# Will this change to a Trainium2 kernel pass its check?

The kernel runs 3 model parts in a row (persimmon, moonl, qwen317) on the 8 cores of one Trainium2 chip. It is written with Tile and Bass and kept as a source tree under src/, which a build step joins into one file. The check builds it, runs it in the instruction-level simulator with the race detector on, and compares the outputs with a reference. The source before the change passes.

## The change

~~~diff
--- a/src/persimmon/middle.py
+++ b/src/persimmon/middle.py
@@ -13,7 +13,7 @@
     received = [getattr(m, f"recv{3 * half + j}") for j in range(3)]
     job.touch(res, rows, m.room2, m.ones, m.bias_rows)
     hold(job.pe, job.bias_row_marks[0], job.ones_ready)
-    hold(dve, own)
+    hold(dve, *own)
     bias = m.ones[0:1, :], m.bias_rows[0:1, :]
     marks, read = fold(job, received, ROWS, WIDTH, banks, rows, res, bias)
     hold(dve, *marks)
--- a/src/persimmon/norm_in.py
+++ b/src/persimmon/norm_in.py
@@ -4,39 +4,43 @@
 from src.common.order import hold
 from src.persimmon.config import BLOCKS, EPS
 Op, Act = mybir.AluOpType, mybir.ActivationFunctionType
-ROWS = 96
+ROWS = 48
+ON_ACT = (2, 5, 8, 11, 14)
 def columns(job):
     m = job.mem
     job.touch(m.norm_cols16, m.norm_cols)
     hold(job.dve, *job.norm_cols_marks)
     job.norm_cols_ready = job.V.tick(job.dve.tensor_copy(m.norm_cols[:], m.norm_cols16[:]))
-def norm_rows(job, arrived):
-    m, dve, x = job.mem, job.dve, job.mem.own_x
-    job.touch(x, m.room)
+def norm_half(job, half, arrived):
+    m, dve = job.mem, job.dve
+    x, out = getattr(m, f"rows{half}"), getattr(m, f"normed{half}")
+    job.touch(x, out, m.room)
     hold(dve, *arrived)
     parts = [x[:, 512 * i : 512 * i + 512] for i in range(4)]
     mean, scale, ready = layer_stats(job, parts, EPS, m.room[:ROWS, :])
     hold(dve, ready)
-    return job.V.tick(dve.tensor_scalar(x[:], x[:], mean, scale, Op.subtract, Op.mult))
-def flip(job, normed, banks):
+    return job.V.tick(dve.tensor_scalar(out[:], x[:], mean, scale, Op.subtract, Op.mult))
+def flip_half(job, half, normed, banks):
     m = job.mem
-    job.touch(m.own_x, m.norm_cols)
+    src, out = getattr(m, f"normed{half}"), getattr(m, f"flipped{half}")
+    job.touch(src, m.norm_cols)
     hold(job.dve, job.norm_cols_ready)
     hold(job.act, job.norm_cols_ready)
-    block = lambda k: m.own_x[:].rearrange("p (c k) -> p k c", k=BLOCKS)[:, k, :]
+    block = lambda k: src[:].rearrange("p (c k) -> p k c", k=BLOCKS)[:, k, :]
     gain, bias = (lambda k: m.norm_cols[:, 0, k : k + 1]), (lambda k: m.norm_cols[:, 1, k : k + 1])
-    marks, _ = flip_rows(job, block, ROWS, BLOCKS, banks, m.own_xT, gain, bias, (normed,))
-    job.result([m.own_xT], marks)
-def arrange(job):
+    marks, _ = flip_rows(job, block, ROWS, BLOCKS, banks, out, gain, bias, (normed,))
+    job.result([out], marks)
+def arrange(job, half):
     m, marks = job.mem, []
+    src = getattr(m, f"first{half}")
     job.touch(m.hT)
     for k in range(BLOCKS):
-        dst = m.hT[:, k, :].rearrange("p (t r i) -> p r t i", t=6, r=8)
-        part = m.first[:, :, k, :].rearrange("p r (t i) -> p r t i", i=16)
-        if k % 3 == 2:
+        dst = m.hT[:, k, 384 * half : 384 * half + 384].rearrange("p (t r i) -> p r t i", t=3, r=8)
+        part = src[:, :, k, :].rearrange("p r (t i) -> p r t i", i=16)
+        if k in ON_ACT:
             marks.append(job.A.tick(job.act.activation(dst, part, Act.Copy)))
         else:
             marks.append(job.V.tick(job.dve.tensor_copy(dst, part)))
-    job.result([m.first], marks[-2:])
+    job.result([src], [marks[-1], marks[-2]])
     return marks
 
--- a/src/persimmon/opening.py
+++ b/src/persimmon/opening.py
@@ -8,11 +8,12 @@
     def __init__(self, job):
         m = self.mem = job.mem
         self.job = job
-        job.touch(m.own_x)
-        batches = [Batch(job, engine, f"own_rows_{n}") for engine, n in ((job.sp, "sp"), (job.act, "act"))]
-        for t in range(6):
-            plan.load_own_rows(job, m.own_x[16 * t : 16 * t + 16, :], t, batches[t % 2])
-        self.own = [b.landed() for b in batches]
+        job.touch(m.rows0, m.rows1)
+        batches = [Batch(job, engine, f"own_rows{half}") for half, engine in enumerate((job.sp, job.act))]
+        for j in range(3):
+            for half, batch in enumerate(batches):
+                plan.load_own_rows(job, half, j, batch)
+        self.own = [[b.landed()] for b in batches]
         plan.load_inputs(job)
         tables.build(job)
         self.rows = Batch(job, job.act, "rows_landed")
@@ -20,31 +21,28 @@
         job.act.preload_act_table_set("natural_log_exp_and_others")
         norms.constants(job)
         job.v_marks, job.qkT_marks = [None] * 6, [None] * 6
-        self.rotation, self.sets, self.full = Rotation(job), {}, {}
-    def norm(self):
+        self.rotation, self.sets, self.full, self.flipped = Rotation(job), {}, {}, {}
+    def norm(self, half):
         job, m = self.job, self.mem
-        normed = norm_in.norm_rows(job, self.own)
-        norm_in.columns(job)
-        norm_in.flip(job, normed, m.banks[6:8])
+        normed = norm_in.norm_half(job, half, self.own[half])
+        if not half:
+            norm_in.columns(job)
+        job.pe_ready = job.tables_ready
+        norm_in.flip_half(job, half, normed, m.banks[4:6] if half else m.banks[6:8])
     def spread(self, vectors):
         tables.vectors(self.job, vectors)
         spread_rows(self.job, self.rows.landed(), self.mem.banks[2:4])
         turn_tables(self.job)
-    def arrange(self):
-        job, m = self.job, self.mem
-        self.flipped = norm_in.arrange(job)
-        plan.load_weights(job, self.flipped[-2:])
-        plan.load_bias_rows(job)
-        job.touch(m.rows0, m.rows1)
-        batch = Batch(job, job.sp, "own_rows_again")
-        for t in range(6):
-            rows = (m.rows0, m.rows1)[t // 3]
-            plan.load_own_rows(job, rows[16 * (t % 3) : 16 * (t % 3) + 16, :], t, batch)
-        self.own = batch.landed()
+    def arrange(self, half):
+        marks = norm_in.arrange(self.job, half)
+        if half:
+            plan.load_weights(self.job, marks[-2:])
+            plan.load_bias_rows(self.job)
+        self.flipped.update(dict.fromkeys(range(3 * half, 3 * half + 3), marks))
     def banks(self, t):
         return (self.mem.banks[7], self.mem.banks[6]) if t == 5 else (self.mem.banks[t % 3], self.mem.banks[3 + t % 3])
     def all(self, t):
-        self.full[t] = project(self.job, t, self.flipped, *self.banks(t))
+        self.full[t] = project(self.job, t, self.flipped[t], *self.banks(t))
     def begin(self, t):
         self.sets[t] = self.rotation.begin(t, self.full[t], *self.banks(t))
     def finish(self, t):
@@ -54,6 +52,8 @@
     def projections(self, tiles):
         for t in tiles:
             self.all(t)
+            if t == 1:
+                self.arrange(1)
             self.begin(t)
             if t:
                 self.finish(t - 1)
--- a/src/persimmon/plan.py
+++ b/src/persimmon/plan.py
@@ -10,7 +10,8 @@
 VECTORS = [f"persimmon_{n}" for n in ("g_m", "b_m", "b_up")]
 def place(mem):
     put = mem.place
-    put("first", (128, 8, 16, 96), BF16, 0, (0, 0))
+    put("first0", (128, 8, 16, 48), BF16, 0, (0, 0))
+    put("first1", (128, 8, 16, 48), BF16, 12288, (0, 0))
     put("gathered0", (128, 8, 16, 48), BF16, 24576, (1, 4))
     put("gathered1", (128, 8, 16, 48), BF16, 36864, (1, 4))
     put("hT", (128, 16, 768), BF16, 24576, (0, 0))
@@ -20,7 +21,7 @@
     put("wup", (128, 16, 1024), BF16, 73728, (0, 4))
     put("wdn", (128, 8, 2048), BF16, 106496, (0, 6))
     put("wo", (128, 2, 2048), BF16, 139264, (0, 2))
-    put("qkT", (128, 4, 768), BF16, 147456, (0, 2))
+    put("qkT", (128, 4, 768), BF16, 147456, (1, 2))
     put("v", (128, 6, 256), BF16, 153600, (0, 2))
     put("hidT", (128, 8, 6, 128), BF16, 139264, (3, 6))
     for i in range(2):
@@ -32,14 +33,14 @@
         put(f"qk_sums{i}", (128, 16), F32, 192256 + 64 * i, (0, 0))
     put("turn_a", (128, 6, 2, 64), F32, 186112, (0, 0))
     put("turn_b", (128, 6, 2, 32), F32, 189184, (0, 0))
-    put("angles", (128, 2, 6, 16), BF16, 211104, (0, 0))
+    put("angles", (128, 2, 6, 16), BF16, 177792, (0, 0))
     put("head_gain", (128, 2, 64), F32, 183744, (0, 0))
     put("small_rows", (1, 896), BF16, 184256, (0, 0))
-    put("norm_cols16", (128, 2, 16), BF16, 192384, (0, 0))
-    put("norm_cols", (128, 2, 16), F32, 192448, (0, 0))
+    put("norm_cols16", (128, 2, 16), BF16, 179968, (0, 0))
+    put("norm_cols", (128, 2, 16), F32, 180032, (0, 0))
     put("qkv_bias", (128, 768), BF16, 190720, (0, 0))
-    put("own_x", (96, 2048), BF16, 173056, (0, 0))
-    put("own_xT", (128, 16, 96), BF16, 177152, (0, 0))
+    put("normed0", (48, 2048), BF16, 147456, (0, 0))
+    put("normed1", (48, 2048), BF16, 173056, (0, 0))
     put("table32", (128, 560), F32, 181248, (0, 0))
     put("vec_rows", (128, 128), BF16, 183488, (0, 0))
     put("res0", (48, 2048), F32, 156672, (1, 5))
@@ -49,8 +50,8 @@
     attend.place(mem, "p_", 173056, (1, 2))
     for i in range(3):
         put(f"send{i}", (128, 2048), BF16, 181248 + 4096 * i, (1, 11))
-    put("flipped0", (128, 16, 48), BF16, 193536, (1, 4))
-    put("flipped1", (128, 16, 48), BF16, 195072, (1, 4))
+    put("flipped0", (128, 16, 48), BF16, 193536, (0, 4))
+    put("flipped1", (128, 16, 48), BF16, 195072, (0, 4))
     put("rows0", (48, 2048), BF16, 196608, (0, 11))
     put("rows1", (48, 2048), BF16, 200704, (0, 11))
     for t in range(6):
@@ -91,9 +92,10 @@
     job.wup_marks = [load(m.wup[:, 4 * k : 4 * k + 4, :], wup[:, 4 * k : 4 * k + 4, :]) for k in range(4)]
     wdn = ins["persimmon_w_down"].rearrange("(k p) c -> p k c", p=128)
     job.wdn_marks = [load(m.wdn[:, 2 * k : 2 * k + 2, :], wdn[:, 2 * k : 2 * k + 2, :]) for k in range(4)]
-def load_own_rows(job, dst, t, batch):
-    first = job.rank if batch.engine is job.sp else job.rank_on_act
-    batch.load(dst, job.ins["persimmon_x"][bass.ds(first * 16 + 128 * t, 16), :])
+def load_own_rows(job, half, j, batch):
+    rows, first = getattr(job.mem, f"rows{half}"), job.rank if batch.engine is job.sp else job.rank_on_act
+    row = first * 16 + 128 * (3 * half + j)
+    batch.load(rows[16 * j : 16 * j + 16, :], job.ins["persimmon_x"][bass.ds(row, 16), :])
 def load_bias_rows(job):
     job.touch(job.mem.bias_rows)
     job.bias_row_marks = []
--- a/src/schedule.py
+++ b/src/schedule.py
@@ -26,19 +26,18 @@
     return lambda tile: getattr(job.mem, f"send{tile % 3}")
 def persimmon_opening(job):
     m, x = job.mem, job.exchange
-    with x.block([m.first[:]], sends=1):
+    with x.block([m.first0[:], m.first1[:]], sends=2):
         with job.section():
             opening = p_opening.Opening(job)
-            opening.norm()
-        x.gather(m.first[:], m.own_xT[:])
+            opening.norm(0)
+        x.gather(m.first0[:], m.flipped0[:])
+        with job.section():
+            opening.norm(1)
+        x.gather(m.first1[:], m.flipped1[:])
     with job.section():
         opening.spread(p_plan.VECTORS + m_plan.VECTORS + q_plan.VECTORS)
-        opening.arrange()
-        opening.projections(range(2))
-    return opening
-def persimmon_projections(job, opening):
-    with job.section():
-        opening.projections(range(2, 5))
+        opening.arrange(0)
+        opening.projections(range(5))
         steps = p_attention.begin(job).tiles(range(6), sender(job))
         advance(steps, 2)
         opening.all(5)
@@ -53,17 +52,16 @@
         advance(steps, 1)
         opening.flip(5, 7)
         opening.close(7)
-    return steps
-def persimmon_attention_up(job, opening):
+    return opening.own, steps
+def persimmon_attention_up(job, own, steps):
     m, x = job.mem, job.exchange
     received = numbered(m, "recv", range(6))
-    own, steps = opening.own, persimmon_projections(job, opening)
     if True:
         for t in range(6):
             if t == 4:
                 with job.section():
                     advance(steps, 1)
-                    normed = p_middle.norm_rows(job, 0, own, m.ring(0, 1, 7))
+                    normed = p_middle.norm_rows(job, 0, own[0], m.ring(0, 1, 7))
                     p_middle.flip_half(job, 0, normed, (m.banks[0], m.banks[1]))
                 x.gather(m.gathered0[:], m.flipped0[:])
             with job.section():
@@ -74,7 +72,7 @@
         up = p_mlp.Up(job)
         with job.section():
             up.blocks(0, range(0, 1))
-            normed = p_middle.norm_rows(job, 1, own, m.ring(6, 7))
+            normed = p_middle.norm_rows(job, 1, own[1], m.ring(6, 7))
             up.blocks(0, range(1, 4))
             p_middle.flip_half(job, 1, normed, (m.banks[4], m.banks[5]))
         x.gather(m.gathered1[:], m.flipped1[:])
@@ -233,9 +231,9 @@
     gathers = [m.gathered0, m.gathered1, m.tokens0, m.tokens1, m.latent0, m.latent1]
     pages = numbered(m, "page", range(6)) + numbered(m, "leaf", range(5))
     with job.tc.manual_schedule():
-        opening = persimmon_opening(job)
+        own, steps = persimmon_opening(job)
         with x.block([t[:] for t in numbered(m, "recv", range(6)) + gathers + pages], sends=35):
-            persimmon_attention_up(job, opening)
+            persimmon_attention_up(job, own, steps)
             gate_up = moonl_attention(job, *persimmon_down_moonl_entry(job))
             moonl_down_qwen317(job, gate_up)
             with job.tc.If(job.rank < 1):
~~~

## Review

Nothing has been printed yet beyond the change itself, which splits the first gather into two halves and moves several tiles in src/persimmon/plan.py. This look opens that file: which tiles lie at which byte offsets, and what do the two trailing numbers of each placement name?

~~~text
$ cat -n src/persimmon/plan.py | sed -n '1,75p'
1	import concourse.bass as bass
2	from src.common import attend
3	from src.common.arena import BF16, F32
4	EIGHT = ("core_a", "core_b", "hbm")
5	SHARDS = {
6	    **{f"persimmon_w_{n}": (None, EIGHT) for n in ("q", "k", "v", "up")},
7	    **{f"persimmon_b_{n}": (EIGHT,) for n in ("q", "k", "v", "up")},
8	    **{f"persimmon_w_{n}": (EIGHT, None) for n in ("o", "down")},
9	}
10	VECTORS = [f"persimmon_{n}" for n in ("g_m", "b_m", "b_up")]
11	def place(mem):
12	    put = mem.place
13	    put("first", (128, 8, 16, 96), BF16, 0, (0, 0))
14	    put("gathered0", (128, 8, 16, 48), BF16, 24576, (1, 4))
15	    put("gathered1", (128, 8, 16, 48), BF16, 36864, (1, 4))
16	    put("hT", (128, 16, 768), BF16, 24576, (0, 0))
17	    for i in range(6):
18	        put(f"recv{i}", (128, 2048), BF16, 4096 * i, (1, 11))
19	    put("wqkv", (128, 3, 16, 256), BF16, 49152, (0, 0))
20	    put("wup", (128, 16, 1024), BF16, 73728, (0, 4))
21	    put("wdn", (128, 8, 2048), BF16, 106496, (0, 6))
22	    put("wo", (128, 2, 2048), BF16, 139264, (0, 2))
23	    put("qkT", (128, 4, 768), BF16, 147456, (0, 2))
24	    put("v", (128, 6, 256), BF16, 153600, (0, 2))
25	    put("hidT", (128, 8, 6, 128), BF16, 139264, (3, 6))
26	    for i in range(2):
27	        put(f"qk{i}", (128, 8, 64), F32, 156672 + 2048 * i, (0, 0))
28	        put(f"turned{i}", (128, 8, 64), F32, 160768 + 2048 * i, (0, 0))
29	        put(f"squares{i}", (128, 8, 64), F32, 164864 + 2048 * i, (0, 0))
30	        put(f"crossed{i}", (128, 8, 32), F32, 168960 + 1024 * i, (0, 0))
31	        put(f"qkr{i}", (128, 512), BF16, 171008 + 1024 * i, (0, 0))
32	        put(f"qk_sums{i}", (128, 16), F32, 192256 + 64 * i, (0, 0))
33	    put("turn_a", (128, 6, 2, 64), F32, 186112, (0, 0))
34	    put("turn_b", (128, 6, 2, 32), F32, 189184, (0, 0))
35	    put("angles", (128, 2, 6, 16), BF16, 211104, (0, 0))
36	    put("head_gain", (128, 2, 64), F32, 183744, (0, 0))
37	    put("small_rows", (1, 896), BF16, 184256, (0, 0))
38	    put("norm_cols16", (128, 2, 16), BF16, 192384, (0, 0))
39	    put("norm_cols", (128, 2, 16), F32, 192448, (0, 0))
40	    put("qkv_bias", (128, 768), BF16, 190720, (0, 0))
41	    put("own_x", (96, 2048), BF16, 173056, (0, 0))
42	    put("own_xT", (128, 16, 96), BF16, 177152, (0, 0))
43	    put("table32", (128, 560), F32, 181248, (0, 0))
44	    put("vec_rows", (128, 128), BF16, 183488, (0, 0))
45	    put("res0", (48, 2048), F32, 156672, (1, 5))
46	    put("res1", (48, 2048), F32, 164864, (1, 7))
47	    for i in range(2):
48	        put(f"relu{i}", (128, 384), F32, 151552 + 1536 * i, (3, 4))
49	    attend.place(mem, "p_", 173056, (1, 2))
50	    for i in range(3):
51	        put(f"send{i}", (128, 2048), BF16, 181248 + 4096 * i, (1, 11))
52	    put("flipped0", (128, 16, 48), BF16, 193536, (1, 4))
53	    put("flipped1", (128, 16, 48), BF16, 195072, (1, 4))
54	    put("rows0", (48, 2048), BF16, 196608, (0, 11))
55	    put("rows1", (48, 2048), BF16, 200704, (0, 11))
56	    for t in range(6):
57	        put(f"page{t}", (128, 2048), BF16, 49152 + 4096 * t, (9, 9))
58	    put("table16", (128, 560), BF16, 204800, (0, 11))
59	    put("vec_cols", (128, 128), F32, 205920, (0, 11))
60	    put("bias_rows", (33, 2048), BF16, 206432, (0, 7))
61	    put("ones", (33, 128), BF16, 211776, (0, 7))
62	    put("room", (128, 32), F32, 210528, (0, 11))
63	    put("room2", (128, 32), F32, 210656, (0, 11))
64	    put("eps", (128, 2), F32, 210784, (0, 11))
65	def load_inputs(job):
66	    m, ins, load = job.mem, job.ins, job.stream.load
67	    job.touch(m.wqkv, m.norm_cols16)
68	    cols = ((j, ins[f"persimmon_{n}"].rearrange("(p k) -> p k", k=16)) for j, n in enumerate(("g_a", "b_a")))
69	    job.norm_cols_marks = [load(m.norm_cols16[:, j, :], src) for j, src in cols]
70	    job.wqkv_marks = [[], []]
71	    for part in range(2):
72	        for j, n in enumerate("qkv"):
73	            w = ins[f"persimmon_w_{n}"].rearrange("(p k) c -> p k c", k=16)
74	            ks = slice(8 * part, 8 * part + 8)
75	            job.wqkv_marks[part].append(load(m.wqkv[:, j, ks, :], w[:, ks, :]))
~~~

The placements show byte offsets and a pair that is likely a first and last phase; qkr1 ends at 173056, where the new normed1 starts, and the p_ tiles are placed from 173056 on. This look lists the source files: in which of them is the arena defined?

~~~text
$ wc -l src/*
    1 src/NAME
  206 src/build.py
   33 src/common/arena.py
  129 src/common/attend.py
   43 src/common/exchange.py
   26 src/common/flip.py
   21 src/common/fold.py
   34 src/common/job.py
   22 src/common/norms.py
   24 src/common/order.py
   21 src/common/products.py
   21 src/common/stream.py
   48 src/common/tables.py
    7 src/common/warm.py
    9 src/main.py
   36 src/moonl/attention.py
    9 src/moonl/config.py
   62 src/moonl/enter.py
   13 src/moonl/middle.py
   41 src/moonl/mlp.py
  100 src/moonl/plan.py
  108 src/moonl/project.py
   13 src/moonl/tail.py
   26 src/persimmon/attention.py
    7 src/persimmon/config.py
   32 src/persimmon/middle.py
   41 src/persimmon/mlp.py
   41 src/persimmon/norm_in.py
   64 src/persimmon/opening.py
  102 src/persimmon/plan.py
   14 src/persimmon/qkv.py
   92 src/persimmon/rotate.py
   17 src/persimmon/tail.py
   70 src/qwen317/attend.py
    5 src/qwen317/config.py
   41 src/qwen317/enter.py
   16 src/qwen317/finish.py
   67 src/qwen317/plan.py
   42 src/qwen317/prepare.py
   34 src/qwen317/project.py
  243 src/schedule.py
 1981 total
~~~

The diff moves angles, norm_cols16 and norm_cols to other bytes and adds normed0 and normed1; qkT stays at 147456 and only its phases change. This look opens src/common/arena.py, which line 3 of plan.py imports: does the arena check overlaps by bytes and phases?

~~~text
$ cat -n src/common/arena.py | sed -n '1,80p'
1	from concourse import mybir
2	from src.common.order import Ring
3	F32, BF16 = mybir.dt.float32, mybir.dt.bfloat16
4	SIZE = {F32: 4, BF16: 2}
5	BASE = 16512
6	BYTES = 212736
7	class Bank:
8	    def __init__(self, pair, half):
9	        self.pair = pair
10	        self.f32 = pair[:, 512 * half : 512 * half + 512]
11	        self.b16 = self.f32.bitcast(BF16)
12	        self.free = None
13	class Arena:
14	    def __init__(self, nc):
15	        self.nc, self.placed, self.mem = nc, [], {}
16	        self.slab = nc.alloc_sbuf_tensor("slab", [128, BYTES], mybir.dt.uint8)
17	        self.pairs = [nc.alloc_psum_tensor(f"pair{i}", [128, 1024], F32) for i in range(4)]
18	        self.banks = [Bank(self.pairs[i // 2], i % 2) for i in range(8)]
19	    def place(self, name, shape, dtype, at, phases):
20	        size = SIZE[dtype]
21	        for n in shape[1:]:
22	            size *= n
23	        assert at % 32 == 0 and at + size <= BYTES, (name, at, size)
24	        for other, lo, hi, first, last in self.placed:
25	            apart = at >= hi or lo >= at + size or phases[0] > last or first > phases[1]
26	            assert apart, f"{name} at {at}+{size} meets {other} at {lo}..{hi}"
27	        self.placed.append((name, at, at + size, *phases))
28	        self.mem[name] = self.nc.alloc_sbuf_tensor_at(name, list(shape), dtype, offset=BASE + at)
29	        return self.mem[name]
30	    def __getattr__(self, name):
31	        return self.__dict__["mem"][name]
32	    def ring(self, *numbers):
33	        return Ring(self.banks[i] for i in numbers)
~~~

Lines 19 to 27 of src/common/arena.py assert that tiles sharing bytes have separate phase ranges, so every moved tile must be measured; touch is not defined there. This look opens src/common/job.py: what do touch, result and section do to order accesses to shared bytes?

~~~text
$ cat -n src/common/job.py | sed -n '1,34p'
1	from contextlib import contextmanager
2	from src.common.arena import Arena
3	from src.common.exchange import Exchange
4	from src.common.order import Clock, hold
5	from src.common.stream import Stream
6	class Job:
7	    def __init__(self, tc, ins, outs):
8	        self.tc, self.nc, self.ins, self.outs = tc, tc.nc, ins, outs
9	        nc = tc.nc
10	        self.pe, self.dve, self.act, self.pool, self.sp = nc.tensor, nc.vector, nc.scalar, nc.gpsimd, nc.sync
11	        self.P, self.V, self.A, self.G = (Clock(tc, f"{n}_count") for n in ("pe", "dve", "act", "pool"))
12	        self.mem = Arena(nc)
13	        self.early, self.late = tc.alloc_semaphore("section_open"), tc.alloc_semaphore("section_result")
14	        self.stream = Stream(self, depth=12)
15	        self.exchange = Exchange(self)
16	        self.rank, self.rank_on_act = self.sp.partition_id(), self.act.partition_id()
17	        self.done, self.results = None, []
18	    @contextmanager
19	    def section(self):
20	        self.done, self.results = {(self.early, 1): [], (self.late, 1): []}, []
21	        with self.tc.tile_critical(done=self.done):
22	            self.pe.nop().then_inc(self.early, 1)
23	            yield
24	            hold(self.pool, *self.results)
25	            self.pool.nop().then_inc(self.late, 1)
26	        self.done = None
27	    def touch(self, *tensors):
28	        listed = self.done[self.early, 1]
29	        for t in tensors:
30	            if all(t.name != x.name for x in listed):
31	                listed.append(t[:])
32	    def result(self, tensors, marks):
33	        self.done[self.late, 1] += [t[:] for t in tensors]
34	        self.results += marks
~~~

Lines 18 to 34 of src/common/job.py show that touched tiles are tied to an early increment on PE and results to a late increment on Pool, inside tile_critical. This look opens the old src/persimmon/opening.py: what does the opening build before the norm?

~~~text
$ cat -n src/persimmon/opening.py | sed -n '1,64p'
1	from src.common import norms, tables
2	from src.common.stream import Batch
3	from src.persimmon import norm_in, plan
4	from src.persimmon.qkv import project
5	from src.persimmon.rotate import Rotation, spread_rows
6	from src.persimmon.rotate import tables as turn_tables
7	class Opening:
8	    def __init__(self, job):
9	        m = self.mem = job.mem
10	        self.job = job
11	        job.touch(m.own_x)
12	        batches = [Batch(job, engine, f"own_rows_{n}") for engine, n in ((job.sp, "sp"), (job.act, "act"))]
13	        for t in range(6):
14	            plan.load_own_rows(job, m.own_x[16 * t : 16 * t + 16, :], t, batches[t % 2])
15	        self.own = [b.landed() for b in batches]
16	        plan.load_inputs(job)
17	        tables.build(job)
18	        self.rows = Batch(job, job.act, "rows_landed")
19	        plan.load_rows(job, self.rows)
20	        job.act.preload_act_table_set("natural_log_exp_and_others")
21	        norms.constants(job)
22	        job.v_marks, job.qkT_marks = [None] * 6, [None] * 6
23	        self.rotation, self.sets, self.full = Rotation(job), {}, {}
24	    def norm(self):
25	        job, m = self.job, self.mem
26	        normed = norm_in.norm_rows(job, self.own)
27	        norm_in.columns(job)
28	        norm_in.flip(job, normed, m.banks[6:8])
29	    def spread(self, vectors):
30	        tables.vectors(self.job, vectors)
31	        spread_rows(self.job, self.rows.landed(), self.mem.banks[2:4])
32	        turn_tables(self.job)
33	    def arrange(self):
34	        job, m = self.job, self.mem
35	        self.flipped = norm_in.arrange(job)
36	        plan.load_weights(job, self.flipped[-2:])
37	        plan.load_bias_rows(job)
38	        job.touch(m.rows0, m.rows1)
39	        batch = Batch(job, job.sp, "own_rows_again")
40	        for t in range(6):
41	            rows = (m.rows0, m.rows1)[t // 3]
42	            plan.load_own_rows(job, rows[16 * (t % 3) : 16 * (t % 3) + 16, :], t, batch)
43	        self.own = batch.landed()
44	    def banks(self, t):
45	        return (self.mem.banks[7], self.mem.banks[6]) if t == 5 else (self.mem.banks[t % 3], self.mem.banks[3 + t % 3])
46	    def all(self, t):
47	        self.full[t] = project(self.job, t, self.flipped, *self.banks(t))
48	    def begin(self, t):
49	        self.sets[t] = self.rotation.begin(t, self.full[t], *self.banks(t))
50	    def finish(self, t):
51	        self.rotation.finish(self.sets[t])
52	    def flip(self, t, bank):
53	        self.rotation.flip(t, self.sets[t], self.mem.banks[bank])
54	    def projections(self, tiles):
55	        for t in tiles:
56	            self.all(t)
57	            self.begin(t)
58	            if t:
59	                self.finish(t - 1)
60	            if t > 1:
61	                self.flip(t - 2, 6 + t % 2)
62	    def close(self, bank):
63	        tables.columns(self.job, self.mem.banks[bank])
64	        self.job.result([self.mem.hT], [self.sets[5].flipped])
~~~

The opening builds tables before the norm. Open hazards: p_ tiles over angles, norm_cols and normed1, qkT over normed0, a second write of flipped0 over a gather read. Which p_ bytes does attend.py show?

~~~text
$ cat -n src/common/attend.py | sed -n '1,70p'
1	from concourse import mybir
2	from src.common.arena import BF16, F32
3	from src.common.order import Ring, Slot, hold
4	from src.common.warm import keep
5	Op, Act = mybir.AluOpType, mybir.ActivationFunctionType
6	AX = mybir.AxisListType
7	def place(mem, prefix, at, phases):
8	    for i in range(2):
9	        mem.place(f"{prefix}probs{i}", (128, 768), BF16, at + 1536 * i, phases)
10	        mem.place(f"{prefix}probsT{i}", (128, 768), BF16, at + 3072 + 1536 * i, phases)
11	        mem.place(f"{prefix}mixT{i}", (128, 256), BF16, at + 6144 + 512 * i, phases)
12	    mem.place(f"{prefix}soft_room", (128, 8), F32, at + 7168, phases)
13	def advance(steps, n):
14	    for _ in range(n):
15	        assert next(steps) is None
16	def finish(steps):
17	    while (done := next(steps)) is None:
18	        pass
19	    return done
20	class Unit:
21	    def __init__(self, tile, head):
22	        self.tile, self.head, self.keys = tile, head, 128 * (tile + 1)
23	class Attention:
24	    def __init__(self, job, view):
25	        m = job.mem
26	        self.job, self.view = job, view
27	        self.score_banks = Ring([m.banks[0:2], m.banks[2:4]])
28	        self.flip_banks, self.mix_bank = m.ring(4, 5), m.banks[6]
29	        self.out_banks, self.late_banks = m.ring(7), m.ring(7, 0, 1, 2, 3)
30	        pair = lambda name: Ring([Slot(getattr(m, f"{view.prefix}{name}{i}")) for i in range(2)])
31	        self.probs, self.flips, self.mixes = pair("probs"), pair("probsT"), pair("mixT")
32	        self.room = getattr(m, f"{view.prefix}soft_room")
33	        self.rooms = Ring([self.room[:, 2 * i : 2 * i + 2] for i in range(4)])
34	        self.chunks, self.copies = [], []
35	    def tiles(self, tiles, send):
36	        units = [Unit(t, h) for t in tiles for h in range(self.view.heads)]
37	        n = len(units)
38	        for i in range(-2, n + 1):
39	            keep(self.job, self.out_banks.items[0], self.view.fillers.get(i, 0))
40	            if i + 2 < n:
41	                self.scores(units[i + 2])
42	            if 0 <= i + 1 < n:
43	                self.soften(units[i + 1])
44	            if 0 <= i < n:
45	                self.flip(units[i])
46	            if i >= 1:
47	                self.mix(units[i - 1])
48	            done = [self.output(self.out_banks) for _ in range(min(self.view.chunks_a_step, len(self.chunks)))]
49	            if i >= 1 and units[i - 1].head == self.view.heads - 1:
50	                self.collect(units[i - 1], send(units[i - 1].tile))
51	            yield done[-1] if done else None
52	        while self.chunks:
53	            yield self.output(self.late_banks)
54	    def scores(self, u):
55	        job, pe = self.job, self.job.pe
56	        u.banks = self.score_banks.next()
57	        u.pair = u.banks[0].pair
58	        job.touch(u.pair, job.mem.table16, *self.view.operands[0])
59	        hold(pe, u.banks[0].free, u.banks[1].free, *self.view.score_marks(u.tile))
60	        for start in range(0, u.keys, 512):
61	            stop = min(start + 512, u.keys)
62	            terms = self.view.score_terms(u.head, u.tile, slice(start, stop))
63	            for j, (q, k) in enumerate(terms):
64	                ends = stop < u.keys and j == len(terms) - 1
65	                pe.matmul(u.pair[:, start:stop], q, k, start=j == 0, stop=ends)
66	        u.scored = job.P.tick(pe.matmul(u.pair[:, u.keys - 128 : u.keys], job.ident, job.causal, start=False, stop=True))
67	    def soften(self, u):
68	        job = self.job
69	        u.probs, room = self.probs.next(), self.rooms.next()
70	        top, u.total = room[:, 0:1], room[:, 1:2]
~~~

The first part of attend.py gives the place function and the start of the tile steps. This look opens the rest: which engines write probabilities and send tiles, and on which marks do the first writes wait?

~~~text
$ cat -n src/common/attend.py | sed -n '71,129p'
71	        job.touch(u.pair, self.room, u.probs.t)
72	        u.p, s = u.probs.t[:, : u.keys], u.pair[:, : u.keys]
73	        hold(job.dve, u.scored)
74	        maxed = job.V.tick(job.dve.tensor_reduce(top, s, AX.X, Op.max, negate=True))
75	        hold(job.act, maxed, u.probs.free)
76	        u.exped = job.A.tick(job.act.activation(u.p, s, Act.Exp, bias=top, accum_out=u.total))
77	        u.banks[0].free = u.banks[1].free = u.exped
78	    def flip(self, u):
79	        job, dve, pe = self.job, self.job.dve, self.job.pe
80	        hold(dve, u.exped)
81	        inverted = job.V.tick(dve.reciprocal(u.total, u.total))
82	        hold(dve, inverted)
83	        ready = job.V.tick(dve.tensor_scalar(u.p, u.p, u.total, None, Op.mult))
84	        u.bank = self.flip_banks.next()
85	        job.touch(u.bank.pair, self.room, u.probs.t, job.mem.table16)
86	        hold(pe, ready, u.bank.free)
87	        for k in range(u.tile + 1):
88	            cut = slice(128 * k, 128 * k + 128)
89	            last = pe.transpose(u.bank.b16[:, cut], u.p[:, cut], job.ident)
90	        u.probs.free = u.turned = job.P.tick(last)
91	    def mix(self, u):
92	        job, pe, view = self.job, self.job.pe, self.view
93	        u.flips = self.flips.next()
94	        job.touch(u.flips.t, self.mix_bank.pair, u.bank.pair, *view.operands[1])
95	        hold(job.dve, u.turned, u.flips.free)
96	        u.bank.free = job.V.tick(job.dve.tensor_copy(u.flips.t[:, : u.keys], u.bank.b16[:, : u.keys]))
97	        hold(pe, u.bank.free, *view.value_marks(u.tile))
98	        if u.head == 0:
99	            hold(pe, self.mix_bank.free)
100	        rows, cols = view.mix_place(u.head)
101	        for k in range(u.tile + 1):
102	            flipped = u.flips.t[:, 128 * k : 128 * k + 128]
103	            last = pe.matmul(self.mix_bank.f32[rows, cols], view.values(u.head, k), flipped, start=k == 0, stop=k == u.tile)
104	        u.flips.free = u.mixed = job.P.tick(last)
105	    def collect(self, u, out):
106	        job, slot = self.job, self.mixes.next()
107	        job.touch(slot.t, self.mix_bank.pair)
108	        hold(job.act, u.mixed, slot.free)
109	        self.mix_bank.free = job.A.tick(job.act.activation(slot.t[:], self.mix_bank.f32[:, :256], Act.Copy))
110	        self.chunks = [(u.tile, slot, self.mix_bank.free, out, n) for n in range(self.view.chunks)]
111	    def output(self, banks):
112	        job, pe, view = self.job, self.job.pe, self.view
113	        tile, slot, mixed, out, n = self.chunks.pop(0)
114	        bank, cut = banks.next(), slice(512 * n, 512 * n + 512)
115	        job.touch(bank.pair, slot.t, out, *view.operands[2])
116	        hold(pe, mixed, bank.free, *view.out_marks)
117	        for k in range(2):
118	            last = pe.matmul(bank.f32, slot.t[:, 128 * k : 128 * k + 128], view.out_weights(k, cut), start=k == 0, stop=k == 1)
119	        slot.free = self.read = job.P.tick(last)
120	        if banks is self.late_banks and n % 2:
121	            hold(job.dve, slot.free)
122	            bank.free = job.V.tick(job.dve.tensor_copy(out[:, cut], bank.f32))
123	        else:
124	            hold(job.act, slot.free)
125	            bank.free = job.A.tick(job.act.activation(out[:, cut], bank.f32, Act.Copy))
126	        self.copies.append(bank.free)
127	        if n == view.chunks - 1:
128	            copies, self.copies = self.copies, []
129	            return tile, out, copies
~~~

The attend file does not set angles; spread_rows and the turn tables come from src/persimmon/rotate.py by opening.py lines 5 and 6. This look opens it: who reads angles and the rotation tiles, and which waits order them?

~~~text
$ cat -n src/persimmon/rotate.py | sed -n '1,80p'
1	from concourse import mybir
2	from src.common.norms import inverse_root
3	from src.common.order import Ring, hold
4	from src.persimmon.config import EPS, HEAD, SCALE, TILES, TURN
5	Op, Act = mybir.AluOpType, mybir.ActivationFunctionType
6	AX = mybir.AxisListType
7	PARTS = ((slice(0, TURN), slice(TURN, 2 * TURN), -1.0), (slice(TURN, 2 * TURN), slice(0, TURN), 1.0))
8	def spread_rows(job, landed, banks):
9	    m, pe = job.mem, job.pe
10	    job.touch(m.ones, m.small_rows, m.qkv_bias, m.head_gain, *(b.pair for b in banks))
11	    job.ones_ready = job.V.tick(job.dve.memset(m.ones[:], 1.0))
12	    hold(pe, job.ones_ready, landed)
13	    pe.matmul(banks[0].f32, m.ones[:1, :], m.small_rows[:, :512], start=True, stop=True)
14	    full = job.P.tick(pe.matmul(banks[1].f32[:, :384], m.ones[:1, :], m.small_rows[:, 512:], start=True, stop=True))
15	    hold(job.dve, full)
16	    banks[0].free = job.V.tick(job.dve.tensor_copy(m.qkv_bias[:, :512], banks[0].f32))
17	    hold(job.act, full)
18	    job.act.activation(m.qkv_bias[:, 512:], banks[1].f32[:, :256], Act.Copy)
19	    gains = m.head_gain[:].rearrange("p j e -> p (j e)")
20	    banks[1].free = job.A.tick(job.act.activation(gains, banks[1].f32[:, 256:384], Act.Copy))
21	    job.spread_marks = [banks[0].free, banks[1].free, landed]
22	def tables(job):
23	    m, pool, G = job.mem, job.pool, job.G
24	    job.touch(m.turn_a, m.turn_b, m.angles, m.head_gain)
25	    hold(pool, *job.spread_marks)
26	    cos, sin = m.angles[:, 0], m.angles[:, 1]
27	    for j, scale in ((0, SCALE), (1, 1.0)):
28	        every = lambda cut: m.head_gain[:, j, cut].unsqueeze(1).broadcast_to([128, TILES, cut.stop - cut.start])
29	        rest = slice(2 * TURN, HEAD)
30	        for to, other, sign in PARTS:
31	            pool.tensor_tensor(m.turn_a[:, :, j, to], cos, every(to), Op.mult)
32	            last = G.tick(pool.tensor_tensor(m.turn_b[:, :, j, to], sin, every(other), Op.mult))
33	            hold(pool, last)
34	            last = G.tick(pool.tensor_scalar(m.turn_b[:, :, j, to], m.turn_b[:, :, j, to], sign * scale, None, Op.mult))
35	        last = G.tick(pool.tensor_copy(m.turn_a[:, :, j, rest], every(rest)))
36	        if scale != 1.0:
37	            hold(pool, last)
38	            last = G.tick(pool.tensor_scalar(m.turn_a[:, :, j, :], m.turn_a[:, :, j, :], scale, None, Op.mult))
39	    job.turn_ready = last
40	class Scratch:
41	    def __init__(self, m, i):
42	        self.qk, self.turned, self.squares = (getattr(m, f"{n}{i}") for n in ("qk", "turned", "squares"))
43	        self.crossed, self.qkr, self.sums = (getattr(m, f"{n}{i}") for n in ("crossed", "qkr", "qk_sums"))
44	        self.squared = self.reduced = self.summed = self.flipped = self.ready = None
45	class Rotation:
46	    def __init__(self, job):
47	        self.job, self.sets = job, Ring([Scratch(job.mem, i) for i in range(2)])
48	    def begin(self, t, full, qk_bank, v_bank):
49	        job, m, s = self.job, self.job.mem, self.sets.next()
50	        dve, act, pool = job.dve, job.act, job.pool
51	        job.touch(m.qkv_bias, m.v, m.turn_a, m.turn_b, qk_bank.pair, v_bank.pair)
52	        job.touch(s.qk, s.turned, s.squares, s.crossed)
53	        hold(dve, full, s.squared, s.summed, *job.spread_marks)
54	        flat = s.qk[:].rearrange("p h e -> p (h e)")
55	        qk = qk_bank.free = job.V.tick(dve.tensor_tensor(flat, qk_bank.f32, m.qkv_bias[:, :512], Op.add))
56	        hold(act, qk, s.reduced)
57	        s.squared = job.A.tick(act.activation(s.squares[:], s.qk[:], Act.Square))
58	        v_bank.free = job.V.tick(dve.tensor_tensor(m.v[:, t, :], v_bank.f32[:, :256], m.qkv_bias[:, 512:], Op.add))
59	        job.v_marks[t] = v_bank.free
60	        four = lambda ap: ap.rearrange("p (j h) e -> p j h e", j=2)
61	        spread = lambda ap: ap.unsqueeze(2).broadcast_to([128, 2, 4, ap.shape[-1]])
62	        hold(pool, qk, job.turn_ready, s.ready)
63	        turned = job.G.tick(pool.tensor_tensor(four(s.turned[:]), four(s.qk[:]), spread(m.turn_a[:, t]), Op.mult))
64	        for to, other, _ in PARTS:
65	            crossed = four(s.crossed[:, :, to])
66	            last = job.G.tick(pool.tensor_tensor(crossed, four(s.qk[:, :, other]), spread(m.turn_b[:, t, :, to]), Op.mult))
67	        hold(pool, turned, last)
68	        both = s.turned[:, :, : 2 * TURN]
69	        s.summed = job.G.tick(pool.tensor_tensor(both, both, s.crossed[:], Op.add))
70	        return s
71	    def finish(self, s):
72	        job, dve = self.job, self.job.dve
73	        sums, scale = s.sums[:, :8], s.sums[:, 8:]
74	        job.touch(s.sums, s.qkr, s.squares, s.turned)
75	        hold(dve, s.squared)
76	        s.reduced = job.V.tick(dve.tensor_reduce(sums, s.squares[:], AX.X, Op.add))
77	        ready = inverse_root(job, scale, sums, 1.0 / HEAD, EPS, s.reduced)
78	        hold(dve, ready, s.summed, s.flipped)
79	        out = s.qkr[:].rearrange("p (h e) -> p h e", h=8)
80	        spread = scale.unsqueeze(2).broadcast_to([128, 8, HEAD])
~~~

rotate.py lines 24 to 39 show Pool reading angles before turn_ready, and line 62 makes begin wait for it, while probsT1 at 177664 to 179200 is first written by DVE in mix behind PE scores; the closing marks for that chain are on later lines. This look opens src/common/flip.py: which tiles and banks does flip_rows touch, and what does it wait for?

~~~text
$ cat -n src/common/flip.py | sed -n '1,26p'
1	from concourse import mybir
2	from src.common.order import hold
3	Op, Act = mybir.AluOpType, mybir.ActivationFunctionType
4	def flip_rows(job, block, rows, blocks, banks, out, gain, bias=None, wait=()):
5	    pe, half, marks = job.pe, (blocks + 1) // 2, []
6	    job.touch(job.mem.table16)
7	    hold(pe, *wait)
8	    for which, bank in enumerate(banks):
9	        ks = range(half) if which == 0 else range(half, blocks)
10	        job.touch(bank.pair)
11	        hold(pe, bank.free)
12	        for at, k in enumerate(ks):
13	            last = pe.transpose(bank.b16[:, rows * at : rows * at + rows], block(k), job.ident[:rows, :rows])
14	        full = job.P.tick(last)
15	        hold(job.dve if which else job.act, full)
16	        for at, k in enumerate(ks):
17	            piece = bank.b16[:, rows * at : rows * at + rows]
18	            if which == 0:
19	                last = job.act.activation(out[:, k, :], piece, Act.Identity, bias=bias(k) if bias else 0.0, scale=gain(k))
20	            elif bias:
21	                last = job.dve.tensor_scalar(out[:, k, :], piece, gain(k), bias(k), Op.mult, Op.add)
22	            else:
23	                last = job.dve.tensor_scalar(out[:, k, :], piece, gain(k), None, Op.mult)
24	        bank.free = (job.V if which else job.A).tick(last)
25	        marks.append(bank.free)
26	    return marks, full
~~~

The flip file gives the bank waits and touches of a row flip; the banks 4 and 5 that the second half flip now uses are reused by project. This look opens src/persimmon/qkv.py: does project wait for bank.free of both banks and for the marks of arrange handed to it?

~~~text
$ cat -n src/persimmon/qkv.py | sed -n '1,14p'
1	from src.common.order import hold
2	from src.persimmon.config import BLOCKS, COLS
3	def project(job, t, flipped, qk_bank, v_bank):
4	    m, pe = job.mem, job.pe
5	    job.touch(m.hT, m.wqkv, qk_bank.pair, v_bank.pair)
6	    hold(pe, qk_bank.free, v_bank.free)
7	    for k in range(BLOCKS):
8	        hold(pe, flipped[k])
9	        if k % 8 == 0:
10	            hold(pe, *job.wqkv_marks[k // 8])
11	        rows, first, last = m.hT[:, k, 128 * t : 128 * t + 128], k == 0, k == BLOCKS - 1
12	        pe.matmul(qk_bank.f32, rows, m.wqkv[:, 0:2, k, :], start=first, stop=last)
13	        end = pe.matmul(v_bank.f32[:, :COLS], rows, m.wqkv[:, 2, k, :], start=first, stop=last)
14	    return job.P.tick(end)
~~~

qkv.py gives the waits of project on banks and hT. rotate.py was read to line 80 only, and the last lines decide when qkT is written over the bytes of normed0. This look reads them: which engine writes qkT, and on which mark?

~~~text
$ cat -n src/persimmon/rotate.py | sed -n '80,92p'
80	        spread = scale.unsqueeze(2).broadcast_to([128, 8, HEAD])
81	        s.ready = job.V.tick(dve.tensor_tensor(out, s.turned[:], spread, Op.mult))
82	    def flip(self, t, s, bank):
83	        job, m, pe = self.job, self.job.mem, self.job.pe
84	        job.touch(m.qkT, m.table16, bank.pair, s.qkr)
85	        hold(pe, s.ready, bank.free)
86	        for j in range(4):
87	            last = pe.transpose(bank.b16[:, 128 * j : 128 * j + 128], s.qkr[:, 128 * j : 128 * j + 128], job.ident)
88	        s.flipped = job.P.tick(last)
89	        hold(job.act, s.flipped)
90	        src = bank.b16[:, :512].rearrange("p (j i) -> p j i", j=4)
91	        bank.free = job.A.tick(job.act.activation(m.qkT[:, :, 128 * t : 128 * t + 128], src, Act.Copy))
92	        job.qkT_marks[t] = bank.free
~~~

rotate.py lines 85 to 91 showed ACT writing qkT after a PE mark, later than the PE reads of normed0. The attention steps now share a section with arrange and the projections, and scores wait on score_marks of a view. This look opens src/persimmon/attention.py: which marks does that view pass, and is qkT read only behind qkT_marks?

~~~text
$ cat -n src/persimmon/attention.py | sed -n '1,26p'
1	from src.common.attend import Attention
2	from src.persimmon.config import HEAD, HEADS
3	class View:
4	    prefix, heads, chunks, chunks_a_step = "p_", HEADS, 4, 1
5	    fillers = {0: 4, 1: 3, 2: 3, 3: 3, 4: 2, 5: 2, 6: 1, 7: 1}
6	    def __init__(self, job):
7	        self.job, self.mem = job, job.mem
8	        self.operands = [job.mem.qkT], [job.mem.v], [job.mem.wo]
9	        self.out_marks = job.wo_marks
10	    def score_marks(self, tile):
11	        return self.job.qkT_marks[: tile + 1]
12	    def score_terms(self, head, tile, keys):
13	        rows, pair = slice(HEAD * (head % 2), HEAD * (head % 2) + HEAD), head // 2
14	        qkT = self.mem.qkT
15	        return [(qkT[rows, pair, 128 * tile : 128 * tile + 128], qkT[rows, 2 + pair, keys])]
16	    def value_marks(self, tile):
17	        return self.job.v_marks[: tile + 1]
18	    def values(self, head, block):
19	        return self.mem.v[:, block, HEAD * head : HEAD * head + HEAD]
20	    def mix_place(self, head):
21	        start = HEAD * (head % 2)
22	        return slice(start, start + HEAD), slice(128 * (head // 2), 128 * (head // 2) + 128)
23	    def out_weights(self, block, cut):
24	        return self.mem.wo[:, block, cut]
25	def begin(job):
26	    return Attention(job, View(job))
~~~

attention.py gives the marks that guard the scores. How a gather's source read is tracked was not shown. Does the changed kernel pass on build, race detector and outputs?

## Verdict

1. The change splits the first gather into halves, keeps rows0 and rows1 loaded once, moves tiles and merges two sections.
2. Placement: arena.py 24-26 demands separate phases where tiles share bytes. first1 ends at 24576 (12288+12288), normed1 at 177152 (173056+4096); shared bytes lie with later-phase tiles.
3. angles lies under p_probsT1 (177664 to 179200). Pool reads it before turn_ready (rotate.py 31-39); begin waits (62). DVE writes probsT1 (attend.py 95-96) behind PE scores on qkT_marks, behind s.ready and s.summed. Closed.
4. norm_cols lies under p_mixT1. ACT and DVE read it in flip_rows; ACT writes mixT1 after u.mixed (attend.py 108), behind later DVE marks. normed0 under qkT and normed1 under probs: PE transposes precede s.flipped (rotate.py 88-91) and u.scored. Closed.
5. Banks 4 and 5: flip.py 24 sets bank.free, qkv.py 6 waits. Closed.
6. project takes arrange(0) marks for tiles 0-2 and arrange(1) marks for 3-5, traced before all(3). Pool waits for an ACT and a DVE mark of each half before first is released. Closed.
7. own becomes lists of one mark; hold unpacks them.
8. Weighs most: the middle norm rewrites flipped0 after a gather read it. That Tile's waits cover the transfer's source is likely, not read. Weighed as open but small. Likely passes.

Forecast: passes.

## The check

~~~text
tile_stack_persimmon_moonl_qwen317.py: 39 modules, 1819 lines
Relative error of output 0 in the simulator: 3.856e-03
Relative error of output 1 in the simulator: 5.331e-03
Relative error of output 2 in the simulator: 5.075e-03
1 passed
~~~

## What the pass rests on

The check passed, with relative errors of 3.856e-03, 5.331e-03 and 5.075e-03; which waits carry this stays unsaid there. The half flips hand flipped0 and flipped1 to the gathers behind late, which Pool raises after holding result marks. Which marks does the changed src/persimmon/norm_in.py pass to job.result in flip_half, and does that line occur once?

~~~text
$ cat -n src/persimmon/norm_in.py | sed -n '1,46p'
1	from concourse import mybir
2	from src.common.flip import flip_rows
3	from src.common.norms import layer_stats
4	from src.common.order import hold
5	from src.persimmon.config import BLOCKS, EPS
6	Op, Act = mybir.AluOpType, mybir.ActivationFunctionType
7	ROWS = 48
8	ON_ACT = (2, 5, 8, 11, 14)
9	def columns(job):
10	    m = job.mem
11	    job.touch(m.norm_cols16, m.norm_cols)
12	    hold(job.dve, *job.norm_cols_marks)
13	    job.norm_cols_ready = job.V.tick(job.dve.tensor_copy(m.norm_cols[:], m.norm_cols16[:]))
14	def norm_half(job, half, arrived):
15	    m, dve = job.mem, job.dve
16	    x, out = getattr(m, f"rows{half}"), getattr(m, f"normed{half}")
17	    job.touch(x, out, m.room)
18	    hold(dve, *arrived)
19	    parts = [x[:, 512 * i : 512 * i + 512] for i in range(4)]
20	    mean, scale, ready = layer_stats(job, parts, EPS, m.room[:ROWS, :])
21	    hold(dve, ready)
22	    return job.V.tick(dve.tensor_scalar(out[:], x[:], mean, scale, Op.subtract, Op.mult))
23	def flip_half(job, half, normed, banks):
24	    m = job.mem
25	    src, out = getattr(m, f"normed{half}"), getattr(m, f"flipped{half}")
26	    job.touch(src, m.norm_cols)
27	    hold(job.dve, job.norm_cols_ready)
28	    hold(job.act, job.norm_cols_ready)
29	    block = lambda k: src[:].rearrange("p (c k) -> p k c", k=BLOCKS)[:, k, :]
30	    gain, bias = (lambda k: m.norm_cols[:, 0, k : k + 1]), (lambda k: m.norm_cols[:, 1, k : k + 1])
31	    marks, _ = flip_rows(job, block, ROWS, BLOCKS, banks, out, gain, bias, (normed,))
32	    job.result([out], marks)
33	def arrange(job, half):
34	    m, marks = job.mem, []
35	    src = getattr(m, f"first{half}")
36	    job.touch(m.hT)
37	    for k in range(BLOCKS):
38	        dst = m.hT[:, k, 384 * half : 384 * half + 384].rearrange("p (t r i) -> p r t i", t=3, r=8)
39	        part = src[:, :, k, :].rearrange("p r (t i) -> p r t i", i=16)
40	        if k in ON_ACT:
41	            marks.append(job.A.tick(job.act.activation(dst, part, Act.Copy)))
42	        else:
43	            marks.append(job.V.tick(job.dve.tensor_copy(dst, part)))
44	    job.result([src], [marks[-1], marks[-2]])
45	    return marks
~~~

Line 32 of norm_in.py passes both marks of flip_rows, the ACT mark of blocks 0 to 7 and the DVE mark of blocks 8 to 15, and job.result([out], marks) stands once in the file. With the DVE mark dropped, does the check report a race between the DVE writes of flipped0 or flipped1 and the gather's read?

The gathers read flipped0 and flipped1 once late is reached, and Pool raises late after the marks given to job.result. flip_rows returns an ACT mark for the first bank and a DVE mark for the second. With the ACT mark alone, Pool has waited for no DVE work on blocks 8 to 15, so late claims that the tile is finished while DVE may still write it. The transfer is then likely unordered against these writes, and the race detector should name them.

~~~diff
--- a/src/persimmon/norm_in.py
+++ b/src/persimmon/norm_in.py
@@ -29,7 +29,7 @@
     block = lambda k: src[:].rearrange("p (c k) -> p k c", k=BLOCKS)[:, k, :]
     gain, bias = (lambda k: m.norm_cols[:, 0, k : k + 1]), (lambda k: m.norm_cols[:, 1, k : k + 1])
     marks, _ = flip_rows(job, block, ROWS, BLOCKS, banks, out, gain, bias, (normed,))
-    job.result([out], marks)
+    job.result([out], marks[:1])
 def arrange(job, half):
     m, marks = job.mem, []
     src = getattr(m, f"first{half}")
~~~

The build likely succeeds, and the simulator should stop with a data race (RaceCondition) on flipped0 or flipped1: a DVE tensor_scalar write of the branch at flip.py line 20 against the remote DMA read of the gather.

~~~text
tile_stack_persimmon_moonl_qwen317.py: 39 modules, 1819 lines
E   concourse.bass_interp.WorkerRaceCondition: Worker process crashed during simulation: 1 (exit code 1), 4 (exit code 1), 5 (exit code 1), 8 (exit code 1)
E   Worker 1 raised bass_rust.RaceCondition: Single-core race (core 0)
E   READ(timed_kernel/flipped0_154) without proper synchronization with prior op WRITE(timed_kernel/flipped0_154) which is DVE instruction #11, but this READ is only synchronized with DVE instructions through #10.
E   Prior Instruction I-330 : DVE TensorScalarPtr wait:S[pe_count]>=2 out=[dt.bfloat16@timed_kernel/flipped0_154_set+384:[[768, 128], [1, 48]]] in=[dt.bfloat16@pair3_set+1024:[[2048, 128], [1, 48]], dt.float32@timed_kernel/norm_cols_134_set+8:[[32, 128], [1, 1]], dt.float32@timed_kernel/norm_cols_134_set+24:[[32, 128], [1, 1]]] op0=AluOpType.mult reverse0=False op1=AluOpType.add reverse1=False apply_transpose=False is_tensor_scalar_addr=False is_scalar_tensor_tensor=False is_tensor_tensor_scan=False negate_second_output=False  layer=timed_kernel
E   Current Instruction I-342 :  PL RemoteDMABroadcastHostgenTriggerAnt wait:S[monotonic_255]>=R[Pool_monotonic_255_cnt] out=[dt.bfloat16@timed_kernel/first0_98_set:[[6144, 128], [1, 6144]]] in=[dt.bfloat16@timed_kernel/flipped0_154_set:[[768, 128], [1, 768]]] contiguous_bytes=1536 remote_sem=119 remote_sem_name=collective_0_88 local_sem_update=SyncUpdate(sync_type='semaphore', id=160, ant_name='DMAHOSTGEN1_88', update_mode='sem-add-imm', update_value=16, update_reg=None) src_stride_d=0 src_stride_i=262144 src_stride_j=0 dst_stride_s=1536 dst_stride_i=262144 dst_stride_j=0 dim_i=128 dim_j=1 dst_shared=False cce=0 cce_dtype=0 replica_group_size=8 port_peer_only=False  layer=timed_kernel
E   Prior WRITE AP: PhysicalAccessPattern(ap=[[768, 128], [1, 48]], offset=384, dtype=dt.bfloat16, dynamic_ap_info=None, memref='timed_kernel/flipped0_154', memsetref='timed_kernel/flipped0_154_set', shape_register=None, bass_ap=None)
E   Current READ AP: PhysicalAccessPattern(ap=[[768, 128], [1, 768]], offset=0, dtype=dt.bfloat16, dynamic_ap_info=None, memref='timed_kernel/flipped0_154', memsetref='timed_kernel/flipped0_154_set', shape_register=None, bass_ap=None)
E   Shadow view of prior WRITE:87
E   Shadow view of current READ:201
E   Prior Instruction Traceback:
E     File "test_sim_stack_persimmon_moonl_qwen317.py", line 1161, in test_tile_stack_persimmon_moonl_qwen317
E       _rtest()
E     File "test_sim_stack_persimmon_moonl_qwen317.py", line 867, in test_tile_stack_persimmon_moonl_qwen317
E       _ret = tile_stack_persimmon_moonl_qwen317_kernel(tc, ins, outs)
E     File "src/main.py:9, in tile_stack_persimmon_moonl_qwen317_kernel
E       schedule__run(common_job__Job(tc, ins, outs))
E     File "src/schedule.py:234, in schedule__run
E       own, steps = schedule__persimmon_opening(job)
E     File "src/schedule.py:32, in schedule__persimmon_opening
E       opening.norm(0)
E     File "src/persimmon/opening.py:31, in norm
E       persimmon_norm_in__flip_half(job, half, normed, m.banks[4:6] if half else m.banks[6:8])
E     File "src/persimmon/norm_in.py:31, in persimmon_norm_in__flip_half
E       marks, _ = common_flip__flip_rows(job, block, persimmon_norm_in__ROWS, persimmon_config__BLOCKS, banks, out, gain, bias, (normed,))
E     File "src/common/flip.py:21, in common_flip__flip_rows
E       last = job.dve.tensor_scalar(out[:, k, :], piece, gain(k), bias(k), common_flip__Op.mult, common_flip__Op.add)
E   Current Instruction Traceback:
E     File "test_sim_stack_persimmon_moonl_qwen317.py", line 1161, in test_tile_stack_persimmon_moonl_qwen317
E       _rtest()
E     File "test_sim_stack_persimmon_moonl_qwen317.py", line 867, in test_tile_stack_persimmon_moonl_qwen317
E       _ret = tile_stack_persimmon_moonl_qwen317_kernel(tc, ins, outs)
E     File "src/main.py:9, in tile_stack_persimmon_moonl_qwen317_kernel
E       schedule__run(common_job__Job(tc, ins, outs))
E     File "src/schedule.py:234, in schedule__run
E       own, steps = schedule__persimmon_opening(job)
E     File "src/schedule.py:33, in schedule__persimmon_opening
E       x.gather(m.first0[:], m.flipped0[:])
E     File "src/common/exchange.py:22, in gather
E       self.send(dst, src, repeat="R p k i -> S p R k i")
E     File "src/common/exchange.py:17, in send
...
E     File "concourse/bass.py", line 830, in remote_dma_broadcast_einops
E   caused by RuntimeError: in instruction I-342: OpDebugInfo(OpDebugInfoData { op_name: None, tensorizer_id: None, filename: Some("tile_stack_persimmon_moonl_qwen317.py"), lineno: Some(79), bass_funcname: Some("common_exchange__Exchange.send"), kernel_name: Some("test_tile_stack_persimmon_moonl_qwen317:timed_kernel"), 
E   (The other workers' errors are in this exception's `raised`, and on stderr.)
1 failed
~~~

## Why

In src/persimmon/norm_in.py, flip_half passes both marks of flip_rows to job.result: an ACT mark for blocks 0 to 7 and a DVE mark for blocks 8 to 15. Pool holds on both before it raises section_result (src/common/job.py), and the gather of flipped0 reads the whole tile. With both marks the check passed; with the DVE mark dropped it stopped with RaceCondition: the remote DMA's read of flipped0 was synchronized with DVE instructions through #10, while the write at offset 384 was #11. The runs do not isolate the moved tiles, the banks, the arrange marks or the later rewrite of flipped0.

In these runs, the gather's source held when the section's result waited for the marks of both engines that filled it, and raced when the DVE mark was missing.

Read before the verdict: src/persimmon/plan.py:1-75, src/common/arena.py:1-80, src/common/job.py:1-34, src/persimmon/opening.py:1-64, src/common/attend.py:1-70, src/common/attend.py:71-129, src/persimmon/rotate.py:1-80, src/common/flip.py:1-26, src/persimmon/qkv.py:1-14, src/persimmon/rotate.py:80-92, src/persimmon/attention.py:1-26.
